# Will this change to a Trainium2 kernel pass its check?

The kernel runs 3 model parts in a row (whispd, granmoe, helium) on the 8 cores of one Trainium2 chip. It is written with Tile and Bass and kept as a source tree under src/, which a build step joins into one file. The check builds it, runs it in the instruction-level simulator with the race detector on, and compares the outputs with a reference. The source before the change passes.

## The change

~~~diff
--- a/src/granmoe/experts.py
+++ b/src/granmoe/experts.py
@@ -5,7 +5,7 @@
 LAST = EXPERTS - 1
 PE_STEPS = "norm gu0 t0 gu1 d0 t1 gu2 d1 t2 gu3 d2 t3 d3 d3b"
 ACT_STEPS = "log rstd s0 s1 s2 s3 y1"
-DVE_STEPS = "weight h0 e0 h1 e1 h2 e2 h3 e3 y0"
+DVE_STEPS = "weight h0 e0 h1 e1 h2 e2 h3 e3 y0 y1b"
 class Experts:
     def __init__(self, k):
         self.k, tile = k, k.banks.tile
@@ -36,7 +36,7 @@
         self.dve.wait(k.nc.tensor, f"e{e}")
         for n in range(2):
             for f in range(FT):
-                one = k.nc.tensor.matmul(self.y[n][:], k[f"ehT{e % 2}"][:, f, :], k[f"wd{e}"][:, f, n * 512:(n + 1) * 512],
+                one = k.nc.tensor.matmul(self.y[n][:], k[f"ehT{e % 2}"][:, f, :], k[f"wd{e}{'ab'[n]}"][:, f, :],
                                          start=e == 0 and f == 0, stop=e == LAST and f == FT - 1)
             if e == LAST or n:
                 self.pe.mark(one, f"d{e}b" if e == LAST and n else f"d{e}")
@@ -70,7 +70,7 @@
                 self.dve.wait(a, f"h{e - 2}")
             self.act.mark(a.activation(k[f"sg{i}"][:], self.gate[i][:], ACT.Silu, scale=rstd[:]), f"s{e}")
         self.pe.wait(a, f"d{LAST}b")
-        self.act.mark(a.copy(k["yb"][:, 512:], self.y[1][:]), "y1")
+        self.act.mark(a.copy(k["yb"][:, 512:768], self.y[1][:, :256]), "y1")
     def vector(self):
         k, v = self.k, self.k.nc.vector
         self.act.wait(v, "rstd")
@@ -89,13 +89,15 @@
             self.dve.mark(v.tensor_copy(k[f"ehT{i}"][:], self.turned[i][:]), f"e{e}")
         self.pe.wait(v, f"d{LAST}")
         self.dve.mark(v.tensor_copy(k["yb"][:, :512], self.y[0][:]), "y0")
+        self.pe.wait(v, f"d{LAST}b")
+        self.dve.mark(v.tensor_copy(k["yb"][:, 768:], self.y[1][:, 256:]), "y1b")
     def finished(self):
         k, out = self.k, {}
         def add(steps, step, *tiles):
             out.setdefault(steps.key(step), []).extend(t[:] for t in tiles)
         for e in range(EXPERTS):
             add(self.pe, f"gu{e}", k[f"wg{e}"], k[f"wu{e}"])
-            add(self.pe, f"d{e}b" if e == LAST else f"d{e}", k[f"wd{e}"])
+            add(self.pe, f"d{e}b" if e == LAST else f"d{e}", k[f"wd{e}a"], k[f"wd{e}b"])
         add(self.pe, "norm", k["sqT"])
         add(self.pe, f"gu{LAST}", k["xgT"])
         add(self.pe, f"t{LAST}", k["hid0"], k["hid1"])
@@ -106,7 +108,7 @@
         add(self.dve, "weight", k["gates"])
         add(self.dve, f"h{LAST}", *self.up, k["sg0"], k["sg1"], k["weight"])
         add(self.dve, f"e{LAST}", *self.turned)
-        add(self.dve, "y0", self.y[0], k["yb"])
+        add(self.dve, "y1b", *self.y, k["yb"])
         return out
 def run(k):
     x = Experts(k)
--- a/src/granmoe/loads.py
+++ b/src/granmoe/loads.py
@@ -6,7 +6,11 @@
             yield Gate(part[1:-1])
             continue
         src = k.ins[f"granmoe_w_{names[part[0]]}"][int(part[1]), :, :].rearrange("(k p) f -> p k f", p=128)
-        yield from pieces(Load("w" + part, src), 2 if part[0] == "d" else 4)
+        if part[0] == "d":
+            for n in range(2):
+                yield from pieces(Load("w" + part + "ab"[n], src[:, :, n * 512:(n + 1) * 512]), 2)
+        else:
+            yield from pieces(Load("w" + part, src), 4)
 def gates(k):
     yield Load("gates", k.ins["granmoe_gates"][:, :])
 
--- a/src/granmoe/plan.py
+++ b/src/granmoe/plan.py
@@ -5,7 +5,7 @@
 BUFS = [
     *[Buf(f"wg{e}", (128, DT, F), BF16, FROM[e], "g_exp") for e in range(4)],
     *[Buf(f"wu{e}", (128, DT, F), BF16, FROM[e], "g_exp") for e in range(4)],
-    *[Buf(f"wd{e}", (128, FT, D), BF16, FROM[e], "g_exp") for e in range(4)],
+    *[Buf(f"wd{e}{n}", (128, FT, D // 2), BF16, FROM[e], "g_exp") for e in range(4) for n in "ab"],
     Buf("gates", (T, 4), BF16, "w_in", "g_exp"),
     Buf("xT", (128, UNIQUE, T), BF16, "g_in", "h_in"),
     Buf("xgT", (128, DT, T), BF16, "g_in", "g_exp"),
--- a/src/schedule.py
+++ b/src/schedule.py
@@ -25,7 +25,7 @@
     yield Gate("mix1")
     yield from wloads.second(k)
     yield from hloads.past(k, "k")
-    yield from gloads.loads(k, "[mix2] g0 u0 d0 g1 [low] u1 d1 g2 u2 d2 g3 u3 d3")
+    yield from gloads.loads(k, "[mix2] g0 u0 g1 u1 [low] d0 g2 u2 d1 g3 u3 d2 d3")
     yield from hloads.weights(k, "kv")
     yield Gate("parts")
     yield from hloads.weights(k, "q")
~~~

## Review

The diff splits each wd tile into two halves, moves the load order in src/schedule.py, and divides the last PSUM copy between two engines. The hunks of src/granmoe/experts.py come first: how are the step lists, the banks and the mark of y1 set up, and what does it wait on?

~~~text
$ cat -n src/granmoe/experts.py | sed -n '1,80p'
1	from src.common.consts import eps
2	from src.common.dt import ACT, ALU, BF16, F32
3	from src.common.steps import Steps
4	from src.granmoe.config import D, DT, EPS, EXPERTS, F, FT, T, UNIQUE
5	LAST = EXPERTS - 1
6	PE_STEPS = "norm gu0 t0 gu1 d0 t1 gu2 d1 t2 gu3 d2 t3 d3 d3b"
7	ACT_STEPS = "log rstd s0 s1 s2 s3 y1"
8	DVE_STEPS = "weight h0 e0 h1 e1 h2 e2 h3 e3 y0"
9	class Experts:
10	    def __init__(self, k):
11	        self.k, tile = k, k.banks.tile
12	        self.pe, self.act, self.dve = Steps(k, "experts_pe", PE_STEPS), Steps(k, "experts_act", ACT_STEPS), Steps(k, "experts_dve", DVE_STEPS)
13	        self.gate = [tile(2 * i, (T, F), F32, "gate_ps") for i in range(2)]
14	        self.up = [tile(2 * i + 1, (T, F), F32, "up_ps") for i in range(2)]
15	        self.turned = [tile(4 + i, (128, FT, T), BF16, "hidT_ps") for i in range(2)]
16	        self.y = [tile(6 + n, (T, 512), F32, "y_ps") for n in range(2)]
17	    def products(self, e, tiles):
18	        k, i = self.k, e % 2
19	        for c in tiles:
20	            for ps, w in ((self.gate[i], k[f"wg{e}"]), (self.up[i], k[f"wu{e}"])):
21	                one = k.nc.tensor.matmul(ps[:], k["xgT"][:, c, :], w[:, c, :], start=c == 0, stop=c == DT - 1)
22	        return one
23	    def token_squares(self):
24	        k = self.k
25	        for c in range(DT):
26	            one = k.nc.tensor.matmul(self.y[1][:, 0:1], k["sqT"][:, c % UNIQUE, :], k["ones"][:, 0:1], start=c == 0, stop=c == DT - 1)
27	        self.pe.mark(one, "norm")
28	    def turn(self, e):
29	        k, i = self.k, e % 2
30	        self.dve.wait(k.nc.tensor, f"h{e}")
31	        for f in range(FT):
32	            one = k.nc.tensor.transpose(self.turned[i][:, f, :], k[f"hid{i}"][:, f * 128:(f + 1) * 128], k["ident"][:])
33	        self.pe.mark(one, f"t{e}")
34	    def down(self, e):
35	        k = self.k
36	        self.dve.wait(k.nc.tensor, f"e{e}")
37	        for n in range(2):
38	            for f in range(FT):
39	                one = k.nc.tensor.matmul(self.y[n][:], k[f"ehT{e % 2}"][:, f, :], k[f"wd{e}"][:, f, n * 512:(n + 1) * 512],
40	                                         start=e == 0 and f == 0, stop=e == LAST and f == FT - 1)
41	            if e == LAST or n:
42	                self.pe.mark(one, f"d{e}b" if e == LAST and n else f"d{e}")
43	    def tensor(self):
44	        first, second = range(DT // 2), range(DT // 2, DT)
45	        self.products(0, first)
46	        self.token_squares()
47	        self.pe.mark(self.products(0, second), "gu0")
48	        for e in range(EXPERTS):
49	            if e < LAST:
50	                if e:
51	                    self.dve.wait(self.k.nc.tensor, f"h{e - 1}")
52	                self.products(e + 1, first)
53	                self.turn(e)
54	                self.pe.mark(self.products(e + 1, second), f"gu{e + 1}")
55	            else:
56	                self.turn(e)
57	            self.down(e)
58	    def scalar(self):
59	        k, a, rstd = self.k, self.k.nc.scalar, self.k["rstd_g"]
60	        self.pe.wait(a, "norm")
61	        self.act.mark(a.activation(rstd[:], self.y[1][:, 0:1], ACT.Ln, bias=eps(k, EPS, T), scale=1.0 / D), "log")
62	        self.act.wait(a, "log")
63	        self.act.mark(a.activation(rstd[:], rstd[:], ACT.Exp, scale=-0.5), "rstd")
64	        k.nc.scalar.preload_act_table(ACT.Silu)
65	        self.act.wait(a, "rstd")
66	        for e in range(EXPERTS):
67	            i = e % 2
68	            self.pe.wait(a, f"gu{e}")
69	            if e > 1:
70	                self.dve.wait(a, f"h{e - 2}")
71	            self.act.mark(a.activation(k[f"sg{i}"][:], self.gate[i][:], ACT.Silu, scale=rstd[:]), f"s{e}")
72	        self.pe.wait(a, f"d{LAST}b")
73	        self.act.mark(a.copy(k["yb"][:, 512:], self.y[1][:]), "y1")
74	    def vector(self):
75	        k, v = self.k, self.k.nc.vector
76	        self.act.wait(v, "rstd")
77	        self.dve.mark(v.tensor_scalar(k["weight"][:], k["gates"][:], k["rstd_g"][:], None, ALU.mult), "weight")
78	        self.dve.wait(v, "weight")
79	        for e in range(EXPERTS):
80	            i = e % 2
~~~

The diff hunk at line 89 of src/granmoe/experts.py adds the copy marked y1b, and the next hunk changes the finished entry of y0 to y1b. What does the rest of the file do with the finished entries and with the three engines?

~~~text
$ cat -n src/granmoe/experts.py | sed -n '80,140p'
80	            i = e % 2
81	            self.act.wait(v, f"s{e}")
82	            if e > 1:
83	                self.pe.wait(v, f"t{e - 2}")
84	            one = v.scalar_tensor_tensor(k[f"hid{i}"][:], self.up[i][:], k["weight"][:, e:e + 1], k[f"sg{i}"][:], ALU.mult, ALU.mult)
85	            self.dve.mark(one, f"h{e}")
86	            self.pe.wait(v, f"t{e}")
87	            if e > 1:
88	                self.pe.wait(v, f"d{e - 2}")
89	            self.dve.mark(v.tensor_copy(k[f"ehT{i}"][:], self.turned[i][:]), f"e{e}")
90	        self.pe.wait(v, f"d{LAST}")
91	        self.dve.mark(v.tensor_copy(k["yb"][:, :512], self.y[0][:]), "y0")
92	    def finished(self):
93	        k, out = self.k, {}
94	        def add(steps, step, *tiles):
95	            out.setdefault(steps.key(step), []).extend(t[:] for t in tiles)
96	        for e in range(EXPERTS):
97	            add(self.pe, f"gu{e}", k[f"wg{e}"], k[f"wu{e}"])
98	            add(self.pe, f"d{e}b" if e == LAST else f"d{e}", k[f"wd{e}"])
99	        add(self.pe, "norm", k["sqT"])
100	        add(self.pe, f"gu{LAST}", k["xgT"])
101	        add(self.pe, f"t{LAST}", k["hid0"], k["hid1"])
102	        add(self.pe, f"d{LAST}b", k["ehT0"], k["ehT1"], k["ident"], k["ones"])
103	        add(self.act, "log", k["eps"])
104	        add(self.act, f"s{LAST}", *self.gate, k["rstd_g"])
105	        add(self.act, "y1", self.y[1], k["yb"])
106	        add(self.dve, "weight", k["gates"])
107	        add(self.dve, f"h{LAST}", *self.up, k["sg0"], k["sg1"], k["weight"])
108	        add(self.dve, f"e{LAST}", *self.turned)
109	        add(self.dve, "y0", self.y[0], k["yb"])
110	        return out
111	def run(k):
112	    x = Experts(k)
113	    with k.tc.tile_critical(name="experts", done=x.finished()):
114	        x.tensor()
115	        x.scalar()
116	        x.vector()
117	    for steps in (x.pe, x.act, x.dve):
118	        steps.all_marked()
~~~

The diff uses k.banks.tile, the y0 and y1 steps, yb and the wd tiles. Where in src/ are these names defined or used outside src/granmoe/experts.py?

~~~text
$ grep -rnE 'banks|"y[01]"|"yb"|"wd|y1b|class Steps|finished\(|g_exp' src
src/main.py:6:    with tc.sbuf_pool(name="arena", bufs=1) as sbuf, tc.sbuf_pool(name="small", bufs=1) as small, tc.psum_pool(name="banks", bufs=1) as psum:
src/schedule.py:12:          "g_in", "g_exp", "g_mix", "h_in", "h_qkv", "h_attn", "h_mix", "h_out", "end"]
src/schedule.py:136:        k.stage("g_exp")
src/schedule.py:139:        x.start("tokens", k["yb"][hconfig.ROWS, :], repeat="R (h t) d -> S (R t) h d", sizes=dict(h=2))
src/schedule.py:140:        parts.start("parts", k["yb"][:], rearrange="R (S t) d -> S (R t) d")
src/common/warm.py:3:    on(k, k.banks.tile(bank, (128, 512), F32, "warm_ps")[:], count)
src/common/ctx.py:2:from src.common.banks import Banks
src/common/ctx.py:7:        self.banks = Banks(psum)
src/common/steps.py:1:class Steps:
src/common/vectors.py:49:        t = self.k.banks.tile(bank, (P, group.columns), BF16, "vec_t")
src/common/norms.py:2:TABLES = "natural_log_exp_and_others"
src/whispd/cross_attn.py:12:        ps = k.banks.tile(4 + j, (rows, HALF), F32, "cq_ps")
src/whispd/cross_attn.py:19:        self.s = k.banks.tile(0, (128, 4, 512), F32, "s2_ps")
src/whispd/cross_attn.py:20:        self.st = k.banks.tile(4, (128, 3, 512), F32, "st2_ps")
src/whispd/cross_attn.py:21:        self.last = k.banks.tile(7, (128, 512), F32, "pv2_ps")
src/whispd/cross_attn.py:96:    def finished(self):
src/whispd/cross_attn.py:108:    with k.tc.tile_critical(name="cross", done=x.finished()):
src/whispd/mix.py:8:def turn(k, out, x, banks):
src/whispd/mix.py:11:        t = k.banks.tile(banks[j], (128, HALF), BF16, "mixT_ps")
src/whispd/result.py:8:    ps = k.banks.tile(bank, (128, 2, KT * n), F32, "xTb_ps")
src/whispd/result.py:13:    for x, out, n, at in ((k["xT"], k["y0"], 128, 0), (k["y0Tb"], k["y0b"], 64, 128)):
src/whispd/result.py:14:        t = k.banks.tile(bank, (n, KT, 128), BF16, "y0_ps")
src/whispd/plan.py:49:    Buf("wdown", (128, KT, D), BF16, "w_in", "w_down"),
src/whispd/plan.py:54:    Buf("y0", (128, D), BF16, "g_mix", "end"),
src/whispd/enter.py:6:def turn(k, h, hT, gain, bias, banks, rows):
src/whispd/enter.py:7:    t = [k.banks.tile(bank, (128, 3, rows * len(h)), BF16, "hT_ps") for bank in banks]
src/whispd/memory.py:9:    t = k.banks.tile(bank, (128, KT, 128), BF16, "memT_ps")
src/whispd/memory.py:17:    ps = k.banks.tile(bank, (128, 384), F32, "ck_ps")
src/whispd/memory.py:21:    ps = k.banks.tile(bank, (128, 384), F32, "ck_ps")
src/whispd/memory.py:30:    ps = k.banks.tile(bank, (128, COLS), F32, "cv_ps")
src/whispd/memory.py:34:    ps = k.banks.tile(bank, (HALF, COLS), F32, "bcv_ps")
src/whispd/self_attn.py:9:    ps = k.banks.tile(bank, (HALF, 2 * HALF), F32, "s1_ps")
src/whispd/self_attn.py:15:    st = k.banks.tile(bank, (HALF, 2, HALF), F32, "st1_ps")
src/whispd/self_attn.py:22:    pv = k.banks.tile(bank, (128, HEADS, V), F32, "pv1_ps")
src/whispd/ffn.py:12:        ps = k.banks.tile(m, (128, HALF), F32, "up_ps")
src/whispd/ffn.py:16:    def __init__(self, k, banks):
src/whispd/ffn.py:18:        self.ps = [k.banks.tile(b, (128, 3, HALF), F32, "down_ps") for b in banks]
src/whispd/ffn.py:27:                pairs = ((k["wdown"][:, m, c * 128:(c + 1) * 128], k["hidT"][:, m, :]) for m in range(KT))
src/whispd/out_proj.py:11:            ps = k.banks.tile(n, (HALF, 384), F32, "o_ps")
src/whispd/qkv.py:25:    for j, (rows, cols, banks) in enumerate(((128, slice(0, 128), (2, 3)), (64, slice(128, COLS), (0, 5)))):
(92 lines in all)
~~~

The lines showed that y0 waits on d3 at line 90 and y1 on d3b at line 72, and that the finished entries go to tile_critical at line 113. Steps comes from src/common/steps.py: how do mark, wait and key count a step, and would an added step y1b disturb them?

~~~text
$ cat -n src/common/steps.py | sed -n '1,60p'
1	class Steps:
2	    def __init__(self, k, name, order):
3	        self.sem = k.tc.alloc_semaphore(name)
4	        self.order, self.at = order.split(), 0
5	    def value(self, step):
6	        return self.order.index(step) + 1
7	    def key(self, step):
8	        return (self.sem, self.value(step))
9	    def mark(self, one, step):
10	        assert self.order[self.at] == step, (step, self.order[self.at])
11	        self.at += 1
12	        return one.then_inc(self.sem, 1)
13	    def wait(self, engine, step):
14	        engine.wait_ge(self.sem, self.value(step))
15	    def all_marked(self):
16	        assert self.at == len(self.order), self.order[self.at:]
~~~

Line 16 of src/granmoe/experts.py places y in banks 6 and 7 through k.banks.tile, and the grep named src/common/ctx.py line 2 as importing Banks from src/common/banks. How does that class place a tile, and does it bind a bank to one reader?

~~~text
$ cat -n src/common/banks.py | sed -n '1,40p'
1	from src.common.dt import nbytes
2	BANK = 2048
3	class Banks:
4	    def __init__(self, pool):
5	        self.pool, self.taken = pool, 0
6	    def tile(self, bank, shape, dtype, name):
7	        assert bank * BANK + nbytes(shape, dtype) <= 8 * BANK, name
8	        self.taken += 1
9	        return self.pool.tile(list(shape), dtype, name=f"{name}_{self.taken}", offset=bank * BANK)
~~~

The diff changes the wd buffers and the load list, and the grep showed the stage list at src/schedule.py line 12 and the readers of yb at lines 139 and 140. Where in src/schedule.py do the load order, the gates and the stage names stand?

~~~text
$ cat -n src/schedule.py | sed -n '1,80p'
1	from concourse.mybir import EngineType
2	from src.common import consts, ids, norms, stream, vectors, warm
3	from src.common.background import Background
4	from src.common.dt import ACT
5	from src.common.exchange import opened
6	from src.common.stream import Gate
7	from src.granmoe import config as gconfig, enter as genter, experts, loads as gloads, plan as gplan, result as gresult, select
8	from src.helium import attn, config as hconfig, enter as henter, loads as hloads, out as hout, past, plan as hplan, qkv as hqkv, rope
9	from src.whispd import config as wconfig, cross_attn, enter, ffn, loads as wloads, masks, memory, mix, plan, qkv, result, self_attn
10	from src.whispd.out_proj import Out
11	STAGES = ["w_in", "w_qkv", "w_self", "w_mix1", "w_out1", "w_cq", "w_cross", "w_mix2", "w_out2", "w_up", "w_down", "w_sum",
12	          "g_in", "g_exp", "g_mix", "h_in", "h_qkv", "h_attn", "h_mix", "h_out", "end"]
13	GROUPS = [*wconfig.VECTORS, *hconfig.VECTORS]
14	SHARDS = {**wconfig.SHARDS, **gconfig.SHARDS, **hconfig.SHARDS}
15	def bufs():
16	    small = [*consts.bufs("w_in", "end"), *ids.bufs("w_in", "end"), *vectors.bufs(GROUPS, "w_in", "h_in")]
17	    return [*small, *plan.BUFS, *gplan.BUFS, *hplan.BUFS]
18	def loads(k):
19	    yield from wloads.loads(k)
20	    yield from hloads.trig(k)
21	    yield from wloads.small(k)
22	    for group in hconfig.VECTORS:
23	        yield from vectors.loads(k, group)
24	    yield from gloads.gates(k)
25	    yield Gate("mix1")
26	    yield from wloads.second(k)
27	    yield from hloads.past(k, "k")
28	    yield from gloads.loads(k, "[mix2] g0 u0 d0 g1 [low] u1 d1 g2 u2 d2 g3 u3 d3")
29	    yield from hloads.weights(k, "kv")
30	    yield Gate("parts")
31	    yield from hloads.weights(k, "q")
32	    yield from hloads.past(k, "v")
33	    yield from hloads.weights(k, "o")
34	def setup(k):
35	    k.vec = vectors.Vectors(k, GROUPS)
36	    k.stream = stream.Stream(k, loads(k))
37	    consts.zeros(k)
38	    k.ids = ids.Ids(k.nc)
39	    k.stage("w_in")
40	    k.nc.scalar.preload_act_table_set(norms.TABLES)
41	    consts.make(k)
42	def self_setup(k):
43	    g = k.nc.gpsimd
44	    masks.run(k)
45	    qkv.set_ones(k, k["v1"])
46	    g.memset(k["pT1"][:, :, 96:], 0.0)
47	def late_setup(k):
48	    g = k.nc.gpsimd
49	    qkv.set_ones(k, k["cv0"])
50	    consts.diagonal(k, "minus_ident", -1.0)
51	    ids.load(k)
52	def self_attention(k, bg):
53	    with opened(k, k["rx1"][:], stream="half", among_all=False) as x:
54	        k.stage("w_qkv")
55	        qkv.run(k, lambda: k.vec.widen(wconfig.VECTORS[1], 4))
56	        late_setup(k)
57	        k.stage("w_self")
58	        self_attn.run(k, bg)
59	        memory.value_bias(k, 2)
60	        k.stage("w_mix1")
61	        x.to_half("mix1", k["mix1"], lambda: k.nc.gpsimd.memset(k["pT2"][:, :, 96:], 0.0))
62	def cross_attention(k, bg, pair, keys, values):
63	    bg.step(7)
64	    pair.to_pair("keys", *keys, memory.KEY_ENGINES, 0)
65	    ffn.constants(k)
66	    def summed():
67	        bg.step(2)
68	    def fill():
69	        bg.step(2)
70	        k.vec.widen(wconfig.VECTORS[2], 2)
71	        bg.step()
72	    k.stage("w_out1")
73	    out = Out(k, "bo_row")
74	    out.run("rx1", "woA", "woB", enter.own_rows(k), "x_1", "h2", "h2T", "whispd_g_c", "whispd_b_c", summed, fill)
75	    bg.step()
76	    k.stage("w_cq")
77	    cross_attn.queries(k)
78	    bg.drain()
79	    pair.to_pair("values", *values, memory.VALUE_ENGINES, 1)
80	    with opened(k, k["rx2"][:], stream="half", among_all=False) as x:
~~~

The stage list stands at lines 11 and 12, and line 28 holds the load order with the gates mix2 and low; steps count by position, so y1b is value 11. Stream and Gate come from src/common/stream.py: how does it assign queues, place tiles and block at a gate?

~~~text
$ cat -n src/common/stream.py | sed -n '1,80p'
1	from typing import NamedTuple
2	from src.common import order
3	RING = 16
4	class Load(NamedTuple):
5	    buf: str
6	    src: object
7	    part: object = slice(None)
8	    queue: str = "sync"
9	class Gate(NamedTuple):
10	    mark: str
11	def pieces(one, count):
12	    n = one.src.shape[1] // count
13	    assert n * count == one.src.shape[1], one.buf
14	    for i in range(count):
15	        cut = (slice(None), slice(i * n, (i + 1) * n))
16	        yield one._replace(src=one.src[cut], part=cut)
17	class Stream:
18	    def __init__(self, k, loads):
19	        self.k, self.loads, self.next, self.count = k, list(loads), 0, 0
20	        self.held = None
21	        self.sems = [k.tc.alloc_semaphore(f"load{i}") for i in range(RING)]
22	    def advance(self):
23	        k = self.k
24	        while self.next < len(self.loads):
25	            one = self.loads[self.next]
26	            if isinstance(one, Gate):
27	                if one.mark not in k.marks:
28	                    return
29	                self.held = k.marks[one.mark]
30	                self.next += 1
31	                continue
32	            if not k.arena.open(one.buf):
33	                return
34	            first = self.next
35	            while self.next < len(self.loads) and getattr(self.loads[self.next], "buf", None) == one.buf:
36	                self.next += 1
37	            self.issue(self.loads[first:self.next])
38	    def issue(self, parts):
39	        k, sem = self.k, self.sems[self.count % RING]
40	        self.count += 1
41	        tile = k[parts[0].buf]
42	        with k.tc.tile_critical(name=f"load_{parts[0].buf}", done={(sem, 16 * len(parts)): [tile[:]]}) as section:
43	            for one in parts:
44	                getattr(k.nc, one.queue).dma_start(out=tile[one.part], in_=one.src).then_inc(sem, 16)
45	        if self.held is not None:
46	            order.after(k, section, self.held, "loads wait for the exchange")
47	            self.held = None
~~~

The diff turns each wd buffer in src/granmoe/plan.py into two with FROM[e] as first stage; Banks places a tile by bank offset without binding a reader. What are FROM and the other buffers of this plan?

~~~text
$ cat -n src/granmoe/plan.py | sed -n '1,40p'
1	from src.common.arena import Buf
2	from src.common.dt import BF16, F32
3	from src.granmoe.config import D, DT, F, FT, ROWS, T, UNIQUE
4	FROM = ("w_in", "w_mix1", "w_cross", "w_out2")
5	BUFS = [
6	    *[Buf(f"wg{e}", (128, DT, F), BF16, FROM[e], "g_exp") for e in range(4)],
7	    *[Buf(f"wu{e}", (128, DT, F), BF16, FROM[e], "g_exp") for e in range(4)],
8	    *[Buf(f"wd{e}", (128, FT, D), BF16, FROM[e], "g_exp") for e in range(4)],
9	    Buf("gates", (T, 4), BF16, "w_in", "g_exp"),
10	    Buf("xT", (128, UNIQUE, T), BF16, "g_in", "h_in"),
11	    Buf("xgT", (128, DT, T), BF16, "g_in", "g_exp"),
12	    Buf("sqT", (128, UNIQUE, T), BF16, "g_in", "g_exp"),
13	    Buf("rstd_g", (T, 1), F32, "g_exp", "g_exp"),
14	    Buf("weight", (T, 4), F32, "g_exp", "g_exp"),
15	    *[Buf(f"{n}{i}", (T, F), BF16, "g_exp", "g_exp") for n in ("sg", "hid") for i in range(2)],
16	    *[Buf(f"ehT{i}", (128, FT, T), BF16, "g_exp", "g_exp") for i in range(2)],
17	    Buf("yb", (T, D), BF16, "g_exp", "h_attn"),
18	    Buf("rx5", (96, 2, D), BF16, "w_sum", "h_in"),
19	    Buf("rx6", (128, D), BF16, "g_in", "h_mix"),
20	    Buf("sel16", (T, ROWS), BF16, "w_in", "g_mix"),
21	    Buf("sum16", (128, ROWS), BF16, "w_in", "h_mix"),
22	    Buf("x16", (ROWS, 768), BF16, "g_mix", "h_mix"),
23	    Buf("y16", (ROWS, D), BF16, "g_mix", "end"),
24	    Buf("rx7", (T, D), BF16, "g_exp", "end"),
25	]
~~~

The yb readers stand at lines 139 and 140 of src/schedule.py, and the gates mix2 and low are named in its line 28. Where in the run are these gates opened, and what follows the experts in the compute order?

~~~text
$ cat -n src/schedule.py | sed -n '80,159p'
80	    with opened(k, k["rx2"][:], stream="half", among_all=False) as x:
81	        k.stage("w_cross")
82	        rope.prepare(k)
83	        cross_attn.run(k)
84	        mix.turn(k, k["mix2"], k["mixn2"], (4, 5))
85	        pair.pair_sent(keys[0], memory.KEY_ENGINES, 0)
86	        pair.pair_sent(values[0], memory.VALUE_ENGINES, 1)
87	        k.stage("w_mix2")
88	        x.to_half("mix2", k["mix2"], lambda: select.rows(k))
89	    k.vec.widen(hconfig.VECTORS[0], 4)
90	    rope.finish(k, 7)
91	    warm.run(k, 18, 3)
92	def feed_forward(k):
93	    with opened(k, k["rx3"][:]) as x:
94	        k.stage("w_out2")
95	        out = Out(k, "bco_row")
96	        gelu = lambda: k.nc.scalar.preload_act_table(ACT.Gelu_apprx_tanh)
97	        down = []
98	        def fill():
99	            warm.run(k, 3, 5)
100	            down.append(ffn.Down(k, (6, 7)))
101	            warm.run(k, 4, 5)
102	        out.run("rx2", "wcoA", "wcoB", k["x_1"], "x_2", "h3", "h3T", "whispd_g_m", "whispd_b_m", lambda: None, fill, gelu, "x_2b")
103	        k.stage("w_up")
104	        ffn.up(k)
105	        k.nc.scalar.preload_act_table_set(norms.TABLES)
106	        k.stage("w_down")
107	        down[0].run()
108	        k.stage("w_sum")
109	        x.gather("low", k["part"][:].rearrange("p c t -> p (c t)"), "R p n -> S p R n")
110	    select.sums(k, "sum16")
111	    select.sums(k, "sum12")
112	    with opened(k, k["rx3b"][:], stream="side") as x:
113	        x.gather("high", k["partb"][:].rearrange("p c t -> p (c t)"), "R p n -> S p R n")
114	    past.run(k)
115	    warm.run(k, 25, 2)
116	def whispd(k):
117	    bg = Background(memory.units(k))
118	    keys, values = ([part(k, j) for j in range(2)] for part in (memory.key_parts, memory.value_parts))
119	    with opened(k, *keys[1], *values[1], stream="pair", sends=2) as pair:
120	        self_setup(k)
121	        warm.run(k, 18, 7)
122	        found = enter.stats(k)
123	        k.stream.advance()
124	        enter.run(k, *found)
125	        warm.run(k, 2, 7)
126	        pair.meet()
127	    self_attention(k, bg)
128	    cross_attention(k, bg, pair, keys, values)
129	    feed_forward(k)
130	def granmoe(k):
131	    k.stage("g_in")
132	    with opened(k, k["rx6"][:], stream="side") as parts:
133	        parts.meet()
134	    with opened(k, k["rx5"][:]) as x:
135	        genter.run(k, (6, 7))
136	        k.stage("g_exp")
137	        experts.run(k)
138	        k.stage("g_mix")
139	        x.start("tokens", k["yb"][hconfig.ROWS, :], repeat="R (h t) d -> S (R t) h d", sizes=dict(h=2))
140	        parts.start("parts", k["yb"][:], rearrange="R (S t) d -> S (R t) d")
141	        x.finish()
142	    parts.finish()
143	    k.nc.scalar.preload_act_table_set(norms.TABLES)
144	    result.high(k, 1)
145	    result.rows(k, 2)
146	    genter.own_rows(k, 3)
147	def helium(k):
148	    k.stage("h_in")
149	    henter.run(k)
150	    henter.token_norms(k)
151	    k.stage("h_qkv")
152	    hqkv.run(k)
153	    with opened(k, k["rx8"][:]) as heads:
154	        k.stage("h_attn")
155	        attn.run(k)
156	        k.stage("h_mix")
157	        heads.start("heads", k["hmix"][:], repeat="R p n -> S p R n")
158	    with opened(k, k["rx7"][:], stream="side", among_all=False) as rows:
159	        heads.finish()
~~~

The gates mix2 and low follow lines 88 and 109 of src/schedule.py, and load semaphores rotate over 16 at line 39 of src/common/stream.py. Banks line 9 puts y[1] at bank 7, now read by two engines. What do the documents say of one bank used by two engines?

~~~text
$ grep -rnE 'same (PSUM )?bank|bank.*(engine|collision|conflict|concurrent|at once|race)|done=|`done`' docs
(library or docs, not printed)
~~~

Line 32 of src/common/stream.py asks k.arena.open, and src/granmoe/plan.py imports Buf from src/common/arena. The wd halves have the same total bytes as before. How does the arena choose offsets and live ranges, and does splitting a buffer move other tiles?

~~~text
$ cat -n src/common/arena.py | sed -n '1,80p'
1	from typing import NamedTuple
2	from src.common.dt import nbytes
3	LIMIT = 200 * 1024
4	STEP = 64
5	class Buf(NamedTuple):
6	    name: str
7	    shape: tuple
8	    dtype: object
9	    first: str
10	    last: str
11	def lay_out(bufs, stages):
12	    at = {s: i for i, s in enumerate(stages)}
13	    span = {b.name: (at[b.first], at[b.last], -(-nbytes(b.shape, b.dtype) // STEP) * STEP) for b in bufs}
14	    assert len(span) == len(bufs), "two buffers of one name"
15	    placed, offsets = [], {}
16	    for b in sorted(bufs, key=lambda b: (span[b.name][0] - span[b.name][1], -span[b.name][2])):
17	        first, last, size = span[b.name]
18	        assert first <= last, b
19	        busy = sorted((o, o + n) for o, n, f, l in placed if f <= last and first <= l)
20	        o = 0
21	        for lo, hi in busy:
22	            if o + size <= lo:
23	                break
24	            o = max(o, hi)
25	        placed.append((o, size, first, last))
26	        offsets[b.name] = o
27	    top = max(o + n for o, n, _, _ in placed)
28	    assert top <= LIMIT, f"SBUF plan takes {top} of {LIMIT} bytes"
29	    return offsets, top
30	class Arena:
31	    def __init__(self, pool, bufs, stages):
32	        self.pool, self.bufs, self.tiles = pool, {b.name: b for b in bufs}, {}
33	        self.at = {s: i for i, s in enumerate(stages)}
34	        self.now = 0
35	        self.offsets, self.top = lay_out(bufs, stages)
36	    def open(self, name):
37	        return self.at[self.bufs[name].first] <= self.now
38	    def __getitem__(self, name):
39	        b = self.bufs[name]
40	        assert self.at[b.first] <= self.now <= self.at[b.last], f"{name} is used outside its stages ({b.first} to {b.last})"
41	        if name not in self.tiles:
42	            self.tiles[name] = self.pool.tile(list(b.shape), b.dtype, name=name, offset=self.offsets[name])
43	        return self.tiles[name]
~~~

The documents pointed to lines 183 to 206 of 02-psum.md: engine accesses to one bank and quadrant without order are reported whatever their bytes. The arena sorts by span and size, limit 204800 at line 28. Does the bank rule also hold for two reads, as those of y[1] now are, and which engines does it cover?

~~~text
$ cat -n docs/trainium-docs/memories/02-psum.md | sed -n '183,230p'
(library or docs, not printed)
~~~

The bank rule holds for two reads too: lines 187 to 206 of 02-psum.md include the pair ScalarE and VectorE, disjoint columns included, and tell that the race detector reports it. The changed copies of y[1] share bank 7 and both wait for d3b. The open question for the check is which complaint comes first.

## Verdict

1. The change splits each wd tile, reorders the loads and divides the copy of y[1]: scalar takes columns 0 to 255 (step y1), vector takes 256 to 511 (y1b).
2. Lines 13 to 16 of src/granmoe/experts.py and line 9 of src/common/banks.py put y[1], T rows of 512 F32 or 2048 bytes, wholly in bank 7. Before, scalar alone copied it at line 73, and vector copied y[0] in bank 6.
3. Now both engines wait for d3b and neither waits for the other's copy: y1 is never awaited by vector in the hunk. Both reads cover the same partitions. The code is a tile_critical body (line 113), where Tile adds no waits between the body's own instructions. The page on PSUM says that unordered accesses of two engines to one bank and quadrant are reported, reads and disjoint columns included. This rule should fire.
4. Step counts: y1b is the eleventh DVE mark, in program order, so src/common/steps.py accepts it. The finished entries list y[1] and yb under y1 and y1b, so later readers of yb wait for both.
5. Loads: both halves follow the stage and gate rules of src/common/stream.py; four more loads shift the ring of 16 semaphores. Its reuse, and a cycle through it, was not closed and stays open, weighed as unlikely.
6. Arena: total bytes are the same, but the order of placement at line 16 of src/common/arena.py changes; the 204800 limit was not recomputed and stays open.
7. The heaviest risk is step 3, a data race on bank 7.

Forecast: data race.

## The check

~~~text
tile_stack_whispd_granmoe_helium.py: 48 modules, 1558 lines
E   concourse.bass_interp.WorkerRaceCondition: Worker process crashed during simulation: 1 (exit code 1), 2 (exit code 1), 3 (exit code 1), 4 (exit code 1), 5 (exit code 1), 6 (exit code 1), 7 (exit code 1), 8 (exit code 1)
E   Worker 1 raised bass_rust.PsumBankConflict: PSUM bank conflict (core 0): DVE READ(y_ps_81_2677) and the earlier Activation READ(y_ps_81_2677) both use PSUM bank 7, partitions 0-31, and nothing orders them: the earlier instruction is Activation instruction #76 and engine DVE is only synchronized with Activation instructions through #75. Two engines may not access one 2048-byte PSUM bank within the same 32-partition quadrant at the same time, reads included and whether or not their bytes overlap (here partitions 0-127 on Activation and 0-127 on DVE): the bank is one single-ported RAM per partition and the hardware does not arbitrate. On trn2 the NEFF runs to completion and NRT reports TRAINIUM_NC_ERROR_TYPE_PSUM_COLLISION (NRT_EXEC_COMPLETED_WITH_ERR, code 1004), a colliding read can return corrupted data and a colliding Activation or DVE write is mostly dropped; measured for every pairing of a PE write, an Activation read or write and a DVE read or write in one block, clean across quadrants and across banks. Order the two with a semaphore wait, or put them on different banks. (neu
E   Prior Instruction I-2836 : ACT TensorCopy wait:S[experts_pe]>=14 out=[dt.bfloat16@yb_2683_set+512:[[1024, 128], [1, 256]]] in=[dt.float32@y_ps_81_2677_set:[[512, 128], [1, 256]]]  update:S[experts_act]++1 layer=timed_kernel
E   Current Instruction I-2863 : DVE TensorCopy wait:S[Activation_88]>=51 out=[dt.bfloat16@yb_2683_set+768:[[1024, 128], [1, 256]]] in=[dt.float32@y_ps_81_2677_set+256:[[512, 128], [1, 256]]]  update:S[experts_dve]++1 layer=timed_kernel
E   Prior READ AP: PhysicalAccessPattern(ap=[[512, 128], [1, 256]], offset=0, dtype=dt.float32, dynamic_ap_info=None, memref='y_ps_81_2677', memsetref='y_ps_81_2677_set', shape_register=None, bass_ap=None)
E   Current READ AP: PhysicalAccessPattern(ap=[[512, 128], [1, 256]], offset=256, dtype=dt.float32, dynamic_ap_info=None, memref='y_ps_81_2677', memsetref='y_ps_81_2677_set', shape_register=None, bass_ap=None)
E   Prior Instruction Traceback:
E     File "test_sim_stack_whispd_granmoe_helium.py", line 1161, in test_tile_stack_whispd_granmoe_helium
E       _rtest()
E     File "test_sim_stack_whispd_granmoe_helium.py", line 867, in test_tile_stack_whispd_granmoe_helium
E       _ret = tile_stack_whispd_granmoe_helium_kernel(tc, ins, outs)
E     File "src/main.py:9, in tile_stack_whispd_granmoe_helium_kernel
E       schedule__run(k)
E     File "src/schedule.py:174, in schedule__run
E       schedule__granmoe(k)
E     File "src/schedule.py:137, in schedule__granmoe
E       granmoe_experts__run(k)
E     File "src/granmoe/experts.py:117, in granmoe_experts__run
E       x.scalar()
E     File "src/granmoe/experts.py:73, in scalar
E       self.act.mark(a.copy(k["yb"][:, 512:768], self.y[1][:, :256]), "y1")
E   Current Instruction Traceback:
E     File "test_sim_stack_whispd_granmoe_helium.py", line 1161, in test_tile_stack_whispd_granmoe_helium
E       _rtest()
E     File "test_sim_stack_whispd_granmoe_helium.py", line 867, in test_tile_stack_whispd_granmoe_helium
E       _ret = tile_stack_whispd_granmoe_helium_kernel(tc, ins, outs)
E     File "src/main.py:9, in tile_stack_whispd_granmoe_helium_kernel
E       schedule__run(k)
E     File "src/schedule.py:174, in schedule__run
E       schedule__granmoe(k)
E     File "src/schedule.py:137, in schedule__granmoe
E       granmoe_experts__run(k)
E     File "src/granmoe/experts.py:118, in granmoe_experts__run
E       x.vector()
E     File "src/granmoe/experts.py:93, in vector
E       self.dve.mark(v.tensor_copy(k["yb"][:, 768:], self.y[1][:, 256:]), "y1b")
E   (The other workers' errors are in this exception's `raised`, and on stderr.)
1 failed
~~~

## Finding the cause

The check answered the question: the conflict on bank 7 is its first complaint, between the scalar copy at line 73 and the vector copy at line 93 of src/granmoe/experts.py. The next question is whether one wait of vector for the step y1 orders the pair, and whether the open ring and cycle hazards then show.

The message is PsumBankConflict on bank 7: the DVE read of y_ps at offset 256 (line 93 of src/granmoe/experts.py) and the Activation read at offset 0 (line 73) have no order between them. Both cover partitions 0 to 127 of one bank. Line 16 places y[1] there whole. The scalar copy waits for experts_pe at 14, which is d3b; the vector copy waits for d3b too, and for nothing of experts_act after s3. Between the instructions of the tile_critical body Tile adds no waits. The added lines with y1b set it off; before them scalar alone copied y[1]. A wait for y1 on vector orders the pair and keeps the wd halves, the load order and the two-engine split. It makes the two halves run in turn, so this part of the speed gain is likely small or lost.

~~~diff
--- a/src/granmoe/experts.py
+++ b/src/granmoe/experts.py
@@ -90,6 +90,7 @@
         self.pe.wait(v, f"d{LAST}")
         self.dve.mark(v.tensor_copy(k["yb"][:, :512], self.y[0][:]), "y0")
         self.pe.wait(v, f"d{LAST}b")
+        self.act.wait(v, "y1")
         self.dve.mark(v.tensor_copy(k["yb"][:, 768:], self.y[1][:, 256:]), "y1b")
     def finished(self):
         k, out = self.k, {}
~~~

The bank conflict should go away, since the vector read now follows the increment of the scalar copy. No cycle should arise in the section. The check likely passes; the reuse of load semaphores stays open.

~~~text
tile_stack_whispd_granmoe_helium.py: 48 modules, 1559 lines
Relative error of output 0 in the simulator: 4.920e-03
Relative error of output 1 in the simulator: 5.107e-03
Relative error of output 2 in the simulator: 6.102e-03
1 passed
~~~

## Why

In src/granmoe/experts.py the change divides the copy of y[1], which lies whole in PSUM bank 7, between two engines: scalar reads columns 0 to 255 (step y1), vector reads columns 256 to 511 (step y1b). Both wait for d3b on experts_pe, and neither waited for the other's copy. The check stopped with PsumBankConflict on bank 7, naming these two reads. With one added line, a wait of vector for y1 on experts_act, and the split wd tiles and new load order kept, the check passed. In the source before the change and the version that passed, the copies out of y[1] after d3b were made by one engine or by two in order; two engines reading separate columns of that bank, with nothing to order them, failed.

Read before the verdict: src/granmoe/experts.py:1-80, src/granmoe/experts.py:80-140, src/common/steps.py:1-60, src/common/banks.py:1-40, src/schedule.py:1-80, src/common/stream.py:1-80, src/granmoe/plan.py:1-40, src/schedule.py:80-159, src/common/arena.py:1-80, docs/trainium-docs/memories/02-psum.md:183-230.
